# Will this change to a Trainium2 kernel pass its check?

The kernel runs 3 model parts in a row (loftr, citri, dsdec) on the 8 cores of one Trainium2 chip. It is written with Tile and Bass and kept as a source tree under src/, which a build step joins into one file. The check builds it, runs it in the instruction-level simulator with the race detector on, and compares the outputs with a reference. The source before the change passes.

## The change

~~~diff
--- a/src/citri/conv.py
+++ b/src/citri/conv.py
@@ -21,7 +21,7 @@
         at += m
     ready = (((k.pool, n.pool + 2),), ((k.pool, n.pool + 3), (k.dve, n.dve + 1)))
     return n._replace(dve=n.dve + 1, pool=n.pool + 5), ready
-def run(k, n, ready, half):
+def run(k, n, ready):
     nc, a = k.nc, k.a
     for s, b in enumerate(ORDER):
         for sem, value in ready[s // 4] if s % 4 == 0 else ():
@@ -31,8 +31,6 @@
         if s in (2, 5, 7):
             ins.then_inc(k.pe, 1)
             n = n._replace(pe=n.pe + 1)
-        if s == 4:
-            n = half(n)
     return n
 def parts(a, i):
     out, at, m = [], 0, (3, 3, 2)[i]
--- a/src/citri/gate.py
+++ b/src/citri/gate.py
@@ -26,7 +26,7 @@
     return n._replace(pe=n.pe + 1)
 def gather(k):
     exchange.broadcast(k.tc, (k.a.e2r[:], k.a.e2s[:], exchange.GATHER))
-def excite(k, n):
+def excite(k, n, more):
     nc, a = k.nc, k.a
     nc.vector.tensor_reduce(a.sq[:, 0:1], a.e2r[:, :, SQ], AX.X, OP.add).then_inc(k.dve, 1)
     nc.scalar.wait_ge(k.dve, n.dve + 1)
@@ -35,19 +35,20 @@
     for h in range(2):
         out = a.x3f[:].rearrange("p b (q h c) -> p h b q c", q=4, h=2)[:, h]
         nc.vector.tensor_tensor(out, parts[:, h, 0], parts[:, 1 - h, 1], OP.add).then_inc(k.dve, 1)
+    n, act = more(n._replace(act=n.act + 1, dve=n.dve + 3)), n.act + 1
     stream.wait(nc.tensor, k, WEX)
-    nc.tensor.wait_ge(k.act, n.act + 1)
+    nc.tensor.wait_ge(k.act, act)
     for o in range(8):
         ins = nc.tensor.matmul(a.f32(4)[:, o:o + 1], a.wex[:, o * 128:o * 128 + 128], a.sqb[:], start=True, stop=True)
     ins.then_inc(k.pe, 1)
     nc.vector.wait_ge(k.pe, n.pe + 1)
     nc.vector.tensor_tensor(a.gl[:, 1, :], a.f32(4)[:, 0:8], a.vc2[:, VEC["b_ex"]:VEC["b_ex"] + 8], OP.add).then_inc(k.dve, 1)
-    nc.scalar.wait_ge(k.dve, n.dve + 4)
+    nc.scalar.wait_ge(k.dve, n.dve + 1)
     nc.scalar.activation(out=a.gl[:, 1, :], in_=a.gl[:, 1, :], func=AF.Tanh, scale=0.5).then_inc(k.act, 1)
     nc.scalar.preload_act_table_set("natural_log_exp_and_others")
-    nc.vector.wait_ge(k.act, n.act + 2)
+    nc.vector.wait_ge(k.act, n.act + 1)
     nc.vector.scalar_tensor_tensor(a.gl[:, 2, :], a.gl[:, 1, :], 1.0, a.gl[:, 0, :], OP.add, OP.mult).then_inc(k.dve, 1)
-    return n._replace(pe=n.pe + 1, act=n.act + 2, dve=n.dve + 5)
+    return n._replace(pe=n.pe + 1, act=n.act + 1, dve=n.dve + 2)
 def forward(k, n):
     nc, a = k.nc, k.a
     x = a.e2r[:, :, X].rearrange("p r (b c) -> p b r c", b=4)
--- a/src/citri/norm.py
+++ b/src/citri/norm.py
@@ -1,26 +1,27 @@
 from src.citri import conv
 from src.citri.config import ORDER, VEC
 from src.common import consts, norms
-def run(k, n, pe, wait, filled, more):
+def run(k, n, pe, fill):
     nc, a = k.nc, k.a
     for i, (engine, copy, sem) in enumerate(((nc.scalar, nc.scalar.copy, k.act), (nc.vector, nc.vector.tensor_copy, k.dve), (nc.scalar, nc.scalar.copy, k.act))):
         engine.wait_ge(k.pe, pe - 2 + i)
         for src, b, c, m in conv.parts(a, i):
             copy(a.ub[:, b, c], src).then_inc(sem, 1)
-    n = n._replace(act=n.act + 4, dve=n.dve + 2)
-    consts.warm(k, 2, 8)
-    nc.tensor.wait_ge(k.act, n.act)
-    nc.tensor.wait_ge(k.dve, n.dve)
+    n = u = n._replace(act=n.act + 4, dve=n.dve + 2)
+    n = fill(0, n)
+    nc.tensor.wait_ge(k.act, u.act)
+    nc.tensor.wait_ge(k.dve, u.dve)
     n = norms.mean(k, n, a.ones10[:], 2, 128, [a.ub[:, b, :] for b in range(8)], a.mu2[:])
-    n = wait(n)
-    consts.warm(k, 6, 6)
+    n = fill(1, n)
     spans = (slice(0, 3), slice(3, 6), slice(6, 8))
     n = norms.center(k, n, [(src, a.c2[:, b, c], a.mu2[:, c], m) for i in range(3) for src, b, c, m in conv.parts(a, i)],
                      [(a.c2[:, s, :], a.c2q[:, s, :], 2 * i + 2) for i, s in enumerate(spans)])
-    n = filled(n)
-    n = norms.deviation(k, n, a.ones10[:], 3, 128, [(a.c2q[:, b, :], n.act - 2 + b // 3) for b in range(8)], a.eps[:, 1:2], a.rs3[:])
-    n = more(n)
-    return norms.scale(k, n, a.c2, a.rs3[:], a.h3, 128, a.vc2, [VEC["g_a"] + b for b in ORDER])
+    squares = n.act
+    n = fill(2, n)
+    n = norms.deviation(k, n, a.ones10[:], 3, 128, [(a.c2q[:, b, :], squares - 2 + b // 3) for b in range(8)], a.eps[:, 1:2], a.rs3[:])
+    act = n.act
+    n = fill(3, n)
+    return norms.scale(k, n, act, a.c2, a.rs3[:], a.h3, 128, a.vc2, [VEC["g_a"] + b for b in ORDER])
 def bias(k, n):
     k.nc.vector.wait_ge(k.act, n.act)
     bias = k.a.vc2[:, VEC["b_a"]:VEC["b_a"] + 8].rearrange("p (h q) -> p q h", h=2)
--- a/src/citri/plan.py
+++ b/src/citri/plan.py
@@ -1,8 +1,8 @@
 WUP, WDOWN, WSQ, WEX = 5, 7, 8, 16
 DENSE = (
-    "ones10 vc2 diag wup wdown wsq vr3 vc3 csb cs turn ub mu2 c2 c2q rs3 gb2 hid2 pat qs qpad whose "
+    "ones10 vc2 diag wup wdown wsq vr3 vc3 csb cs turn ub mu2 c2 c2q rs3 pat qs qpad whose "
 )
 PAIR = (
-    "ident brow pat y0o gb2 h3p hid2 vc2 wup wdown wsq ysb psend wgate wuk wukT lat3 lat4 rot wkv wex "
+    "brow pat y0o gb2 h3 h3p hid2 vc2 wup wdown wsq ysb psend wgate latT2 lat3 lat4 rot wkv wex "
 )
 
--- a/src/common/norms.py
+++ b/src/common/norms.py
@@ -25,9 +25,9 @@
     nc.scalar.wait_ge(k.act, n.act + 1)
     nc.scalar.activation(out=rstd, in_=rstd, func=AF.Exp, scale=-0.5).then_inc(k.act, 1)
     return n._replace(pe=n.pe + 1, act=n.act + 2)
-def scale(k, n, c, rstd, out, width, vectors, gains):
+def scale(k, n, act, c, rstd, out, width, vectors, gains):
     nc = k.nc
-    nc.vector.wait_ge(k.act, n.act)
+    nc.vector.wait_ge(k.act, act)
     for b, g in enumerate(gains):
         nc.vector.scalar_tensor_tensor(out[:, b, 0:width], c[:, b, :], vectors[:, g:g + 1], rstd, OP.mult, OP.mult).then_inc(k.dve, 1)
     return n._replace(dve=n.dve + len(gains))
--- a/src/dsdec/cache.py
+++ b/src/dsdec/cache.py
@@ -1,13 +1,14 @@
 from src.common import stream
 from src.dsdec.plan import LAT, ROT, WUK
 from src.common import transposes
-def keys(k, n, bank):
-    nc, a = k.nc, k.a
-    stream.wait(nc.tensor, k, WUK)
-    transposes.turn(k, bank, ((a.wuk[:, c, h, :], h * 512 + c * 128) for h in range(2) for c in range(4))).then_inc(k.pe, 1)
-    nc.vector.wait_ge(k.pe, n.pe + 1)
-    nc.vector.tensor_copy(a.wukT[:].rearrange("p h c -> p (h c)"), a.bf(bank)).then_inc(k.dve, 1)
-    return n._replace(pe=n.pe + 1, dve=n.dve + 1)
+def turn_keys(k, n, bank):
+    stream.wait(k.nc.tensor, k, WUK)
+    transposes.turn(k, bank, ((k.a.wuk[:, c, h, :], h * 512 + c * 128) for h in range(2) for c in range(4))).then_inc(k.pe, 1)
+    return n._replace(pe=n.pe + 1)
+def copy_keys(k, n, bank, pe):
+    k.nc.vector.wait_ge(k.pe, pe)
+    k.nc.vector.tensor_copy(k.a.wukT[:].rearrange("p h c -> p (h c)"), k.a.bf(bank)).then_inc(k.dve, 1)
+    return n._replace(dve=n.dve + 1)
 def turned(k, n, first, banks):
     for i, (*pair, act, dve) in enumerate(banks):
         for h in range(2):
--- a/src/dsdec/plan.py
+++ b/src/dsdec/plan.py
@@ -1,6 +1,6 @@
 LAT, WUK, WQ, ROT, WUV, WO, WGATE, WUP, WDOWN = (4, 10, 11, 13, 14, 17), 9, 12, 15, 18, 22, 23, 24, 25
 GATE = (
-    "ident ones5 eps e2r sq sqb vc2 gl wex x3f x3 x3q xg vc3 r3 r3c ones10 wq3 wkv qn qr turn wukT rot rotT lat3 lat4 lat5 latT3 latT4 latT5 wuv0 wuv1 wuv2 wdown hid2 precv yT y0o y1T "
+    "ident ones5 eps e2r sq sqb vc2 gl wex wuk x3f x3 x3q xg vc3 r3 r3c ones10 wq3 wkv qn qr turn wukT rot rotT lat3 lat4 lat5 latT3 latT4 latT5 wuv0 wuv1 wuv2 wdown hid2 precv yT y0o y1T "
 )
 ATTEND = (
     "ones5 ident eps qall qpad kvall latn lsq newg lrs vc3 krt turn latT0 latT1 latT2 latT3 latT4 latT5 rotT newT P smx sown snew dg PT whose pn PTn lat0 lat1 lat2 lat3 lat4 lat5 ctxT wuv0 wuv1 wuv2 "
--- a/src/loftr/mlp.py
+++ b/src/loftr/mlp.py
@@ -21,7 +21,7 @@
     n = filled(n)
     n = norms.deviation(k, n, a.ones5[:], 0, NP, [(a.c1q[:, b, :], n.act - 1 + b // 2) for b in range(4)], a.eps[:, 0:1], a.rs2[:])
     consts.warm(k, 1, 16)
-    return norms.scale(k, n, a.c1, a.rs2[:], a.h2, NP, a.vc1, [VEC["g_m"] + b for b in range(4)])
+    return norms.scale(k, n, n.act, a.c1, a.rs2[:], a.h2, NP, a.vc1, [VEC["g_m"] + b for b in range(4)])
 def bias(k, n):
     k.nc.vector.wait_ge(k.act, n.act)
     k.nc.vector.tensor_copy(k.a.h2[:, :, NP:NP + 1], k.a.vc1[:, VEC["b_m"]:VEC["b_m"] + 4].unsqueeze(2)).then_inc(k.dve, 1)
--- a/src/loftr/out.py
+++ b/src/loftr/out.py
@@ -1,17 +1,19 @@
 from src.citri.config import OWN_IN
 from src.common import transposes
 C = (150, 32)
-PIECES = ((OWN_IN[0], 3, 0, 0), (C, 4, 0, 0), (OWN_IN[1], 4, 512, 32))
+PIECES = ((OWN_IN[0], 4, 0, 0), (C, 5, 0, 0), (OWN_IN[1], 5, 512, 32))
 def turn(k, n):
-    for (first, m), bank, at, _ in PIECES:
+    for i, ((first, m), bank, at, _) in enumerate(PIECES):
         ins = transposes.turn(k, bank, ((k.a.y0c[:, b, first:first + m], at + b * 128) for b in range(4)))
-    ins.then_inc(k.pe, 1)
-    return n._replace(pe=n.pe + 1)
-def copy(k, n, pe, mark):
-    k.nc.vector.wait_ge(k.pe, pe)
-    for i, ((_, m), bank, at, row) in enumerate(PIECES):
-        k.nc.vector.tensor_copy(k.a.y0r[row:row + m, min(i, 1), :], k.a.bf(bank)[:m, at:at + 512]).then_inc(mark, 1)
-    return n
+        if i != 1:
+            ins.then_inc(k.pe, 1)
+    return n._replace(pe=n.pe + 2)
+def copy(k, n, pe, pieces):
+    for i in pieces:
+        (_, m), bank, at, row = PIECES[i]
+        k.nc.scalar.wait_ge(k.pe, pe - 1 + min(i, 1))
+        k.nc.scalar.copy(k.a.y0r[row:row + m, min(i, 1), :], k.a.bf(bank)[:m, at:at + 512]).then_inc(k.act, 1)
+    return n._replace(act=n.act + len(pieces))
 def stored(k, every, out):
     own = [(out[first:first + n, :], k.a.y0r[row:row + n, t, :]) for first, n, row, t in ((96, 116, 0, 0), (0, 12, 32, 1), (1024, 32, 0, 1))]
     return own + [(out[first:last, :], every[first:last, :]) for first, last in ((212, 1024), (12, 96), (1056, 1280))]
--- a/src/loftr/plan.py
+++ b/src/loftr/plan.py
@@ -4,6 +4,6 @@
     "csb "
 )
 DENSE = (
-    "ident e0 eps edge lat0 lat1 lat2 latT0 latT1 latT2 wuk wq3 sall sn sd qT neg mixT x brow wo x1b ones5 mu1 c1 c1q rs2 h2 gb1 vc1 wmup hid1 wmdown y0c y0o "
+    "ident e0 eps edge lat0 lat1 lat2 latT0 latT1 wuk wq3 sall sn sd qT neg mixT x brow wo x1b ones5 mu1 c1 c1q rs2 h2 gb1 vc1 wmup hid1 wmdown y0c y0o "
 )
 
--- a/src/schedule.py
+++ b/src/schedule.py
@@ -43,7 +43,7 @@
     return wait, lambda n: cache.copied(k, n, b, (bank,), before[0], alone=True)
 def second(k, n):
     a = k.a
-    with section(k, "dense", "01234567", plan1.DENSE + plan2.DENSE, ("h3", 1, "h3"), ("y0r", 3, "y0r")):
+    with section(k, "dense", "01234567", plan1.DENSE + plan2.DENSE, ("h3", 1, "h3"), ("y0r", 1, "y0r")):
         stream.behind(k, 1)
         n = vectors.columns(k, n)
         n = mlp.bias(k, n)
@@ -63,30 +63,41 @@
         stream.run(k, plan3.WUK, [load3.keys(k), *(load3.cache(k, b) for b in range(1, 3)), load3.queries(k)])
         down.bias(k)
         n, ready = conv.edges(k, n)
-        n = conv.run(k, n, ready, lambda n: out.copy(k, out.turn(k, n), n.pe + 1, k.mark.y0r))
+        n = conv.run(k, n, ready)
         c = n.pe
         n = vectors.blank(k, n)
-        pe, banks = [], ((6, 7, 0, 0),)
-        def more(n):
+        pe, one, two = [], ((4, 6, n.act + 5, 0),), []
+        def fill(i, n):
             pe.append(n.pe)
-            return cache.turned(k, n, 2, banks)
-        n = norm2.run(k, n, c, *between(k, 1, (4, 5, 0, 0)), more)
+            if i == 0:
+                return out.copy(k, out.turn(k, n), n.pe + 2, (0,))
+            if i == 1:
+                return cache.turned(k, n, 1, one)
+            if i == 2:
+                n = cache.copied(k, n, 1, one, pe[1], alone=True)
+                two.append((7, 4, 0, n.dve))
+                return n
+            k.nc.scalar.preload_act_table_set("gelu_apprx_tanh_and_others")
+            return out.copy(k, cache.turned(k, n, 2, two), pe[0] + 2, (1, 2))
+        n = norm2.run(k, n, c, fill)
         k.nc.vector.wait_ge(k.dve, n.dve)
         k.nc.vector.nop().then_inc(k.mark.h3, 1)
-        n, d = cache.copied(k, n, 2, banks, pe[0]), n.dve
-        n = u = up.run(k, n, True, d)
+        k.nc.scalar.wait_ge(k.act, n.act)
+        k.nc.scalar.nop().then_inc(k.mark.y0r, 1)
         close(k, n, "dense")
     k.tc.no_sync_barrier()
-    return n, [u.act - 3 + b for b in range(4)]
-def half(k, n, free):
-    with section(k, "pair", "0123", plan2.PAIR, ("gate", 3, "e2s", "45")):
+    return n, pe[3], two
+def half(k, n, pe, two):
+    with section(k, "pair", "01237", plan2.PAIR, ("gate", 3, "e2s", "45")):
         n = vectors.pad(k, n, k.a.wgate)
-        n = cache.keys(k, n, 4)
+        dve = n.dve
+        n = cache.copied(k, n, 2, two, pe)
+        n = up.run(k, n, True, dve)
         before = n.act
         stream.behind(k, 2)
         stream.run(k, plan3.LAT[3], [load3.cache(k, 3), load3.cache(k, 4), load3.rotary(k), load2.excite(k)])
         load3.latent(k)
-        n = up.run(k, n, False, free=free, between=down.rows(k, n, before))
+        n = up.run(k, n, False, free=[before - 3 + b for b in range(4)], between=down.rows(k, n, before))
         n = n._replace(pe=n.pe + 1)
         n = gate.sums(k, n, k.mark.gate)
         m, act = n, n.act
@@ -101,7 +112,8 @@
         stream.behind(k, 3)
         stream.run(k, plan3.LAT[5], load3.third(k))
         n = down.own(k, n, range(5))
-        n = gate.excite(k, n)
+        t = cache.turn_keys(k, n, 5)
+        n = gate.excite(k, t, lambda n: cache.copy_keys(k, n, 5, t.pe))
         n = w = down.own(k, n, range(5, 8))
         spots = ((2, 3, 0, 0),)
         n = cache.turned(k, n, 3, spots)
@@ -161,10 +173,10 @@
     n = first(k)
     state.gather(k)
     stream.release(k)
-    n, free = second(k, n)
+    n, *two = second(k, n)
     pair.norm(k)
     stream.release(k)
-    n = half(k, n, free)
+    n = half(k, n, *two)
     gate.gather(k)
     stream.release(k)
     pair.parts(k, n, lambda arm: rows.arm_sends(k, arm, out.places(k, k.y0), k.far.y0, k.sent.y0), k.y0[:, :], a.y0r[:])
~~~

## Review

The diff moves the latT2 cache.copied and the first up.run across the end of section dense in src/schedule.py; cache.turned and out.copy move within that section. How is second ordered before the change, which section arguments name tiles, banks and marks, and which calls follow the moved ones?

~~~text
$ cat -n src/schedule.py | sed -n '1,80p'
1	from src.citri import conv, down, gate, pair, up
2	from src.citri import load as load2
3	from src.citri import norm as norm2
4	from src.citri import out as out2
5	from src.citri import plan as plan2
6	from src.common import consts, rows, stream
7	from src.common.kernel import START
8	from src.common.sections import close, section, solo
9	from src.dsdec import cache, context, final, latent, scores, vectors, weights
10	from src.dsdec import down as down3
11	from src.dsdec import load as load3
12	from src.dsdec import mlp as mlp3
13	from src.dsdec import oproj as oproj3
14	from src.dsdec import plan as plan3
15	from src.dsdec import query as query3
16	from src.loftr import kv, load, mlp, norm, oproj, out, query, state
17	from src.loftr import plan as plan1
18	def first(k):
19	    with section(k, "state", "01234567", plan1.STATE, ("state", 4, "ssend")):
20	        load.start(k)
21	        n = consts.fixed(k, START)
22	        k.nc.tensor.wait_ge(k.dve, 1)
23	        consts.warm(k, 3, 60)
24	        n, ready = norm.run(k, n)
25	        n = p = kv.project(k, n, ready)
26	        consts.warm(k, 5, 12)
27	        n = kv.counts(k, n)
28	        n = kv.activate(k, n, p.pe)
29	        n = kv.state(k, n, k.mark.state)
30	        n = query.project(k, n)
31	        n = load2.taps(k, n)
32	        n = load2.columns(k, n)
33	        n = load.columns(k, n)
34	        n = consts.means(k, n)
35	        n = state.blank(k, n)
36	        close(k, n, "state")
37	    return n
38	def between(k, b, bank):
39	    before = []
40	    def wait(n):
41	        before.append(n.pe)
42	        return cache.turned(k, n, b, (bank,))
43	    return wait, lambda n: cache.copied(k, n, b, (bank,), before[0], alone=True)
44	def second(k, n):
45	    a = k.a
46	    with section(k, "dense", "01234567", plan1.DENSE + plan2.DENSE, ("h3", 1, "h3"), ("y0r", 3, "y0r")):
47	        stream.behind(k, 1)
48	        n = vectors.columns(k, n)
49	        n = mlp.bias(k, n)
50	        n = norm2.bias(k, n)
51	        n = conv.diagonals(k, n, range(8))
52	        n = down.begin(k, n)
53	        stream.run(k, plan1.WMUP, [*load.weights(k, "w_mup", "w_mdown"), load3.cache(k, 0)])
54	        consts.warm(k, 5, 30)
55	        n = state.total(k, n)
56	        n = query.mix(k, n)
57	        n = o = oproj.run(k, n)
58	        n = mlp.norm(k, n, *between(k, 0, (3, 4, 0, 0)))
59	        n = mlp.up(k, n)
60	        n = vectors.turn(k, n)
61	        n = mlp.down(k, n)
62	        stream.run(k, plan2.WUP, load2.second(k, o.pe))
63	        stream.run(k, plan3.WUK, [load3.keys(k), *(load3.cache(k, b) for b in range(1, 3)), load3.queries(k)])
64	        down.bias(k)
65	        n, ready = conv.edges(k, n)
66	        n = conv.run(k, n, ready, lambda n: out.copy(k, out.turn(k, n), n.pe + 1, k.mark.y0r))
67	        c = n.pe
68	        n = vectors.blank(k, n)
69	        pe, banks = [], ((6, 7, 0, 0),)
70	        def more(n):
71	            pe.append(n.pe)
72	            return cache.turned(k, n, 2, banks)
73	        n = norm2.run(k, n, c, *between(k, 1, (4, 5, 0, 0)), more)
74	        k.nc.vector.wait_ge(k.dve, n.dve)
75	        k.nc.vector.nop().then_inc(k.mark.h3, 1)
76	        n, d = cache.copied(k, n, 2, banks, pe[0]), n.dve
77	        n = u = up.run(k, n, True, d)
78	        close(k, n, "dense")
79	    k.tc.no_sync_barrier()
80	    return n, [u.act - 3 + b for b in range(4)]
~~~

In second, mark y0r is raised three times by out.copy and h3 once by a vector nop, and up.run with True is the last call before close in the dense section. From the half hunk of the diff: what stands in half after the moved calls, and which banks does the pair section have?

~~~text
$ cat -n src/schedule.py | sed -n '80,159p'
80	    return n, [u.act - 3 + b for b in range(4)]
81	def half(k, n, free):
82	    with section(k, "pair", "0123", plan2.PAIR, ("gate", 3, "e2s", "45")):
83	        n = vectors.pad(k, n, k.a.wgate)
84	        n = cache.keys(k, n, 4)
85	        before = n.act
86	        stream.behind(k, 2)
87	        stream.run(k, plan3.LAT[3], [load3.cache(k, 3), load3.cache(k, 4), load3.rotary(k), load2.excite(k)])
88	        load3.latent(k)
89	        n = up.run(k, n, False, free=free, between=down.rows(k, n, before))
90	        n = n._replace(pe=n.pe + 1)
91	        n = gate.sums(k, n, k.mark.gate)
92	        m, act = n, n.act
93	        n = down.partial(k, n, range(1), act)
94	        n = gate.squeeze(k, n, k.mark.gate)
95	        n = down.partial(k, n, range(1, 8), act)
96	        close(k, n, "pair")
97	    return n
98	def third(k, n):
99	    a = k.a
100	    with section(k, "gate", "01234567", plan3.GATE, ("kvs", 1, "kvs"), ("qs", 2, "qs"), ("y1r", 1, "y1r")):
101	        stream.behind(k, 3)
102	        stream.run(k, plan3.LAT[5], load3.third(k))
103	        n = down.own(k, n, range(5))
104	        n = gate.excite(k, n)
105	        n = w = down.own(k, n, range(5, 8))
106	        spots = ((2, 3, 0, 0),)
107	        n = cache.turned(k, n, 3, spots)
108	        consts.warm(k, 5, 6)
109	        n = gate.forward(k, n)
110	        n = f = query3.norm(k, n)
111	        n = c = cache.copied(k, n, 3, spots, w.pe, alone=True)
112	        n = h = down.scaled(k, n, w.pe)
113	        n = query3.project(k, n, f, (k.dve, c.dve), k.mark.kvs)
114	        n = query3.absorb(k, n, k.mark.qs)
115	        k.nc.tensor.wait_ge(k.mark.qs, 2)
116	        n = g = down.gated(k, n, h.act)
117	        n = cache.rotary(k, n, (1, 2, 3))
118	        consts.warm(k, 6, 10)
119	        n = cache.latents(k, n, 4, ((4, 0, 0), (5, 7, 0)))
120	        n = out2.turn(k, n, g.dve, k.mark.y1r)
121	        close(k, n, "gate")
122	    return n
123	def fourth(k, n):
124	    with section(k, "attend", "01234567", plan3.ATTEND, ("mixs", 1, "mixs")):
125	        stream.behind(k, 4)
126	        stream.run(k, plan3.WUV + 3, load3.fourth(k))
127	        t = latent.turn(k, n)
128	        n = p = scores.pack(k, t)
129	        n = final.blank(k, n)
130	        n = vectors.pad(k, n, k.a.wupg)
131	        n = g = latent.gains(k, n, t.pe)
132	        k.nc.tensor.wait_ge(k.act, p.act)
133	        k.nc.tensor.wait_ge(k.dve, p.dve)
134	        n = scores.past(k, n, 0, range(2))
135	        n = key = latent.sums(k, n)
136	        n = u = scores.past(k, n, 0, range(2, 5))
137	        n = weights.maximum(k, n, 0, u.pe)
138	        n = scores.new(k, n, key.dve)
139	        n = b = weights.bias(k, n, 0)
140	        n = e = weights.powers(k, n, 0, b.dve)
141	        n = v = scores.past(k, n, 1, range(5))
142	        n = f = weights.factors(k, n, 0, e.act)
143	        n = c = weights.turn(k, n, 0, f.dve)
144	        n = weights.maximum(k, n, 1, v.pe)
145	        n = b = weights.bias(k, n, 1)
146	        n = x = latent.back(k, n, key.dve)
147	        consts.warm(k, 7, 8)
148	        n = e = weights.powers(k, n, 1, b.dve)
149	        n = context.context(k, n, 0, (0, 1), ((k.act, c.act), (k.dve, x.dve)))
150	        n = f = weights.factors(k, n, 1, e.act)
151	        n = c = weights.turn(k, n, 1, f.dve)
152	        n = context.context(k, n, 0, (2, 3), ())
153	        n = context.context(k, n, 1, range(4), ((k.dve, c.dve),))
154	        n = context.copies(k, n, n.pe)
155	        n = context.mix(k, n, k.mark.mixs)
156	        consts.warm(k, 3, 24)
157	        close(k, n, "attend")
158	    return n
159	def run(k):
~~~

The pair section opens banks 0123 with gate arguments ending in 45, and cache.keys with bank 4 stood before up.run; in third, gate.excite runs between two down.own calls. From the diff's cache.turned and cache.copied: which waits and increments do they carry, and which engine copies to which tile?

~~~text
$ cat -n src/dsdec/cache.py | sed -n '1,60p'
1	from src.common import stream
2	from src.dsdec.plan import LAT, ROT, WUK
3	from src.common import transposes
4	def keys(k, n, bank):
5	    nc, a = k.nc, k.a
6	    stream.wait(nc.tensor, k, WUK)
7	    transposes.turn(k, bank, ((a.wuk[:, c, h, :], h * 512 + c * 128) for h in range(2) for c in range(4))).then_inc(k.pe, 1)
8	    nc.vector.wait_ge(k.pe, n.pe + 1)
9	    nc.vector.tensor_copy(a.wukT[:].rearrange("p h c -> p (h c)"), a.bf(bank)).then_inc(k.dve, 1)
10	    return n._replace(pe=n.pe + 1, dve=n.dve + 1)
11	def turned(k, n, first, banks):
12	    for i, (*pair, act, dve) in enumerate(banks):
13	        for h in range(2):
14	            k.nc.tensor.wait_ge(*((k.dve, dve) if h else (k.act, act)))
15	            if h == 0:
16	                stream.wait(k.nc.tensor, k, LAT[first + i])
17	            cols = [slice(128 * (2 * h + c), 128 * (2 * h + c) + 128) for c in range(2)]
18	            transposes.turn(k, pair[h], ((k.a.lat[first + i][:, j, cols[c]], c * 512 + j * 128) for c in range(2) for j in range(4))).then_inc(k.pe, 1)
19	    return n._replace(pe=n.pe + 2 * len(banks))
20	def copied(k, n, first, banks, pe, alone=False):
21	    nc = k.nc
22	    act, dve = (nc.scalar, nc.scalar.copy, k.act), (nc.vector, nc.vector.tensor_copy, k.dve)
23	    for i, (*pair, _, _) in enumerate(banks):
24	        for h, (engine, copy, sem) in enumerate((dve if alone else act, dve)):
25	            engine.wait_ge(k.pe, pe + 2 * i + h + 1)
26	            copy(k.a.latT[first + i][:, 2 * h:2 * h + 2, :].rearrange("p c s -> p (c s)"), k.a.bf(pair[h])).then_inc(sem, 1)
27	    m = len(banks)
28	    return n._replace(act=n.act + (0 if alone else m), dve=n.dve + (2 * m if alone else m))
29	def latents(k, n, first, banks):
30	    banks = [(x, y, n.act + left, n.dve + left) for x, y, left in banks]
31	    return copied(k, turned(k, n, first, banks), first, banks, n.pe)
32	def rotary(k, n, banks):
33	    nc, a = k.nc, k.a
34	    stream.wait(nc.tensor, k, ROT)
35	    for i in range(3):
36	        bank = a.bf(banks[i])
37	        transposes.turn(k, banks[i], ((a.rot[:, 2 * i + b, j, :], b * 512 + j * 128) for b in range(2) for j in range(4))).then_inc(k.pe, 1)
38	        engine, copy, sem = ((nc.scalar, nc.scalar.copy, k.act) if i == 1 else (nc.vector, nc.vector.tensor_copy, k.dve))
39	        engine.wait_ge(k.pe, n.pe + i + 1)
40	        copy(a.rotT[:, 2 * i:2 * i + 2, :].rearrange("p b s -> p (b s)"), bank[0:64, :]).then_inc(sem, 1)
41	    return n._replace(pe=n.pe + 3, act=n.act + 1, dve=n.dve + 2)
~~~

cache.turned makes tensor wait on k.act for the first bank and k.dve for the second; copied has vector or scalar wait on k.pe. Hazards named: bank 5 in third between the new copy_keys read and consts.warm(k, 5, 6); banks 4 to 7 in fill; free counts; placements of h3, latT2, wuk. From down.own and down.rows, what does tensor wait for there?

~~~text
$ cat -n src/citri/down.py | sed -n '1,80p'
1	from src.citri.config import NEXT, SUM, VEC
2	from src.citri.pair import HALF
3	from src.citri.plan import WDOWN
4	from src.common import stream
5	from src.common.gemm import block, product
6	from src.common.ops import AF, OP
7	W, BANK = 14, 5
8	def begin(k, n):
9	    a = k.a
10	    k.nc.gpsimd.memset(a.pat[:, 0:6], 1.0).then_inc(k.pool, 1)
11	    k.nc.gpsimd.memset(a.pat[:, 6:7], 128.0).then_inc(k.pool, 1)
12	    k.nc.gpsimd.memset(a.pat[:, 7:14], 0.0).then_inc(k.pool, 1)
13	    return n._replace(pool=n.pool + 3)
14	def bias(k):
15	    k.nc.sync.dma_start(out=k.a.brow[0:1, 0:2, :].rearrange("o i c -> o (i c)"), in_=k.ins["citri_b_down0"].rearrange("(o c) -> o c", o=1)).then_inc(k.small.bdown, 16)
16	def rows(k, n, act):
17	    nc, a = k.nc, k.a
18	    out = [a.f32(BANK)[:, o * W:o * W + W] for o in range(8)]
19	    def piece(i):
20	        nc.tensor.wait_ge(k.act, act + i + 1)
21	        for o in range(8):
22	            ins = nc.tensor.matmul(out[o], block(a.wdown, i, o), a.hid2[:, i, :, NEXT.start:SUM + 1:2], start=False, stop=i == 7, skip_group_check=True)
23	        return ins
24	    def between(o):
25	        if o == 0:
26	            stream.wait(nc.tensor, k, WDOWN)
27	            nc.tensor.wait_ge(k.small.bdown, 16)
28	            nc.tensor.wait_ge(k.act, act)
29	            for i in range(8):
30	                nc.tensor.matmul(out[i], a.brow[:, i // 4, i % 4 * 128:i % 4 * 128 + 128], a.pat[:], start=i == 0, stop=False, skip_group_check=True)
31	        elif o > 1:
32	            piece(o - 2)
33	        if o == 7:
34	            piece(6)
35	            piece(7).then_inc(k.pe, 1)
36	    return between
37	def partial(k, n, blocks, act):
38	    nc, a = k.nc, k.a
39	    for i, o in enumerate(blocks):
40	        out = a.f32(o % 4)[:, 0:128]
41	        if o >= 4:
42	            nc.tensor.wait_ge(k.act, act + o - 3)
43	        product(k, out, ((block(a.wdown, i, o), a.hid2[:, i, 1, 0:128]) for i in range(8))).then_inc(k.pe, 1)
44	        at = VEC["b_down"] + o
45	        nc.scalar.wait_ge(k.pe, n.pe + i + 1)
46	        nc.scalar.activation(out=a.psend[:, o, :], in_=out, func=AF.Identity, bias=a.vc2[:, at:at + 1]).then_inc(k.act, 1)
47	    return n._replace(pe=n.pe + len(blocks), act=n.act + len(blocks))
48	def own(k, n, blocks):
49	    for o in blocks:
50	        ins = product(k, k.a.f32(6 + o // 4)[:, o % 4 * 128:o % 4 * 128 + 128], ((block(k.a.wdown, i, o), k.a.hid2[:, i, 0, 0:128]) for i in range(8)))
51	        if o % 4 == 3:
52	            ins.then_inc(k.pe, 1)
53	            n = n._replace(pe=n.pe + 1)
54	    return n
55	def scaled(k, n, pe):
56	    for o in range(8):
57	        k.nc.scalar.wait_ge(k.pe, pe - 1 + o // 4)
58	        k.nc.scalar.mul(k.a.yT[:, o, :], k.a.f32(6 + o // 4)[:, o % 4 * 128:o % 4 * 128 + 128], k.a.gl[:, 2, o:o + 1]).then_inc(k.act, 1)
59	    return n._replace(act=n.act + 8)
60	def gated(k, n, act):
61	    nc, a = k.nc, k.a
62	    nc.vector.wait_ge(k.pair.parts, HALF)
63	    for o in range(8):
64	        nc.vector.scalar_tensor_tensor(a.y1T[:, o, :], a.precv[:, o, :], a.gl[:, 2, o:o + 1], a.y0o[:, o % 4, :], OP.mult, OP.add).then_inc(k.dve, 1)
65	    nc.vector.wait_ge(k.act, act)
66	    for h in range(2):
67	        s = slice(4 * h, 4 * h + 4)
68	        nc.vector.wait_ge(k.dve, n.dve + 4 * h + 4)
69	        nc.vector.tensor_tensor(a.y1T[:, s, :], a.y1T[:, s, :], a.yT[:, s, :], OP.add).then_inc(k.dve, 1)
70	    return n._replace(dve=n.dve + 10)
~~~

down.own holds no wait on tensor, and in down.rows tensor writes bank 5 after waits on k.act, with bias rows from brow. After gate.excite in third stand down.own, cache.turned with waits on zero, and consts.warm(k, 5, 6). In src/common/consts.py, what does consts.warm write, and does it wait for anything?

~~~text
$ cat -n src/common/consts.py | sed -n '1,40p'
1	import math
2	import concourse.bass as bass
3	import numpy as np
4	from src.common import transposes
5	from src.common.ops import AF, OP
6	from src.loftr.config import EPS, EPS_MIX, ROWS, SMALL
7	def fixed(k, n):
8	    nc, a = k.nc, k.a
9	    for t, v in ((a.ones5[:], 1 / 512), (a.brow[:], 0.0), (a.e0[:], 0.0)):
10	        nc.vector.memset(t, v).then_inc(k.dve, 1)
11	    nc.vector.wait_ge(k.dve, n.dve + 3)
12	    for t, v in ((a.e0[0:1, :], 1.0), *((a.eps[:, i:i + 1], v) for i, v in enumerate((EPS, EPS_MIX, EPS_MIX * SMALL, math.log(SMALL))))):
13	        nc.vector.memset(t, v).then_inc(k.dve, 1)
14	    nc.gpsimd.memset(a.ident[:], 0.0).then_inc(k.pool, 1)
15	    nc.gpsimd.wait_ge(k.pool, n.pool + 1)
16	    nc.gpsimd.affine_select(out=a.ident[:], in_=a.ident[:], compare_op=OP.not_equal, fill=1.0, base=0, pattern=[[-1, 128]], channel_multiplier=1).then_inc(k.pool, 1)
17	    return n._replace(dve=n.dve + 8, pool=n.pool + 2)
18	def means(k, n):
19	    for t, v in ((k.a.ones10[:], 1 / 1024), (k.a.ones11[:], 1 / 2048)):
20	        k.nc.vector.memset(t, v).then_inc(k.dve, 1)
21	    return n._replace(dve=n.dve + 2)
22	def warm(k, bank, count):
23	    for i in range(count):
24	        k.nc.tensor.matmul(k.a.f32(bank)[:, 0:128], k.a.ones5[:], k.a.ones5[:], start=True, stop=True)
25	def edges(k, engine, pid):
26	    table = np.ones((8, 128, 4), np.float32)
27	    own = np.zeros(256, np.float32)
28	    for first, count, before, after in ROWS:
29	        own[first + before:first + count - after] = 1
30	    table[:, :, 0], table[:, :, 1] = own[:128], own[128:]
31	    table[0, :, 2] = 0
32	    table[7, :, 3] = 0
33	    masks = k.nc.inline_tensor(table, name="masks")
34	    engine.dma_start(out=k.a.edge[:], in_=masks[bass.ds(pid, 1), :, :].rearrange("o p f -> (o p) f")).then_inc(k.small.edge, 16)
35	def rows(engine, sem, tile, vectors):
36	    at = 0
37	    for v in vectors:
38	        flat = v.rearrange("(r c) -> r c", c=128) if len(v.shape) == 1 else v.rearrange("j (b c) -> (j b) c", c=128)
39	        engine.dma_start(out=tile[at:at + flat.shape[0], :], in_=flat).then_inc(sem, 16)
40	        at += flat.shape[0]
~~~

consts.warm writes the first 128 float columns of its bank by tensor matmul with no wait, so bank 5 is guarded only by earlier waits on tensor. From the gate.py hunk: do the printed lines of gate.excite, and of sums and squeeze before it, make tensor wait for the vector copy in bank 5?

~~~text
$ cat -n src/citri/gate.py | sed -n '1,62p'
1	from src.citri.config import NEXT, VEC
2	from src.citri.down import BANK, W
3	from src.citri.plan import WEX, WSQ
4	from src.common import exchange, stream
5	from src.common.ops import AF, AX, OP, spread
6	from src.common.gemm import product
7	ROWS, X, SQ = slice(0, 96), slice(96, 120), 120
8	def sums(k, n, mark):
9	    nc, a = k.nc, k.a
10	    y = a.f32(BANK)[:, 0:8 * W].rearrange("p (b j c) -> p b j c", b=8, j=2)
11	    nc.gpsimd.wait_ge(k.pool, n.pool)
12	    nc.gpsimd.tensor_copy(a.e2s[:, X].rearrange("p (b c) -> p b c", b=4), a.y0o[:, :, NEXT]).then_inc(mark, 1)
13	    nc.vector.wait_ge(k.pe, n.pe)
14	    with nc.allow_low_precision(reason="sums of all positions as operands of PE"):
15	        nc.vector.tensor_reduce(a.ysb[:], y[:, :, :, 6], AX.X, OP.add).then_inc(k.dve, 1)
16	    nc.vector.tensor_copy(a.e2s[:, ROWS].rearrange("p (b j c) -> p b j c", b=8, j=2), y[:, :, :, 0:6]).then_inc(mark, 1)
17	    return n._replace(dve=n.dve + 1)
18	def squeeze(k, n, mark):
19	    nc, a = k.nc, k.a
20	    stream.wait(nc.tensor, k, WSQ)
21	    nc.tensor.wait_ge(k.dve, n.dve)
22	    out = a.f32(4)[:, 0:1]
23	    product(k, out, ((a.wsq[:, i, :], a.ysb[:, i:i + 1]) for i in range(8))).then_inc(k.pe, 1)
24	    nc.vector.wait_ge(k.pe, n.pe + 1)
25	    nc.vector.tensor_copy(a.e2s[:, SQ:SQ + 1], out).then_inc(mark, 1)
26	    return n._replace(pe=n.pe + 1)
27	def gather(k):
28	    exchange.broadcast(k.tc, (k.a.e2r[:], k.a.e2s[:], exchange.GATHER))
29	def excite(k, n):
30	    nc, a = k.nc, k.a
31	    nc.vector.tensor_reduce(a.sq[:, 0:1], a.e2r[:, :, SQ], AX.X, OP.add).then_inc(k.dve, 1)
32	    nc.scalar.wait_ge(k.dve, n.dve + 1)
33	    nc.scalar.activation(out=a.sqb[:], in_=a.sq[:, 0:1], func=AF.Relu, scale=1 / 1024, bias=a.vc2[:, VEC["b_sq"]:VEC["b_sq"] + 1]).then_inc(k.act, 1)
34	    parts = a.e2r[:, :, ROWS].rearrange("p (q h) (b j c) -> p h j b q c", h=2, b=8, j=2)
35	    for h in range(2):
36	        out = a.x3f[:].rearrange("p b (q h c) -> p h b q c", q=4, h=2)[:, h]
37	        nc.vector.tensor_tensor(out, parts[:, h, 0], parts[:, 1 - h, 1], OP.add).then_inc(k.dve, 1)
38	    stream.wait(nc.tensor, k, WEX)
39	    nc.tensor.wait_ge(k.act, n.act + 1)
40	    for o in range(8):
41	        ins = nc.tensor.matmul(a.f32(4)[:, o:o + 1], a.wex[:, o * 128:o * 128 + 128], a.sqb[:], start=True, stop=True)
42	    ins.then_inc(k.pe, 1)
43	    nc.vector.wait_ge(k.pe, n.pe + 1)
44	    nc.vector.tensor_tensor(a.gl[:, 1, :], a.f32(4)[:, 0:8], a.vc2[:, VEC["b_ex"]:VEC["b_ex"] + 8], OP.add).then_inc(k.dve, 1)
45	    nc.scalar.wait_ge(k.dve, n.dve + 4)
46	    nc.scalar.activation(out=a.gl[:, 1, :], in_=a.gl[:, 1, :], func=AF.Tanh, scale=0.5).then_inc(k.act, 1)
47	    nc.scalar.preload_act_table_set("natural_log_exp_and_others")
48	    nc.vector.wait_ge(k.act, n.act + 2)
49	    nc.vector.scalar_tensor_tensor(a.gl[:, 2, :], a.gl[:, 1, :], 1.0, a.gl[:, 0, :], OP.add, OP.mult).then_inc(k.dve, 1)
50	    return n._replace(pe=n.pe + 1, act=n.act + 2, dve=n.dve + 5)
51	def forward(k, n):
52	    nc, a = k.nc, k.a
53	    x = a.e2r[:, :, X].rearrange("p r (b c) -> p b r c", b=4)
54	    t = a.x3f[:].rearrange("p b (r c) -> p b r c", r=8)
55	    out = a.x3[:].rearrange("p b (r c) -> p b r c", r=8)
56	    nc.vector.wait_ge(k.dve, n.dve)
57	    nc.vector.tensor_tensor(a.x3f[:], a.x3f[:], spread(a.gl[:, 2, :], 2, 48), OP.mult).then_inc(k.dve, 1)
58	    nc.vector.wait_ge(k.dve, n.dve + 1)
59	    for h in range(2):
60	        nc.vector.tensor_tensor(out[:, 4 * h:4 * h + 4], t[:, 4 * h:4 * h + 4], x, OP.add).then_inc(k.dve, 1)
61	    return n._replace(dve=n.dve + 3)
~~~

In gate.excite tensor waits for WEX and for k.act n.act + 1, the scalar Relu at line 33, which waits only for the vector reduce at line 31; the new copy of bank 5 comes later on vector. Remaining guard in third: stream.wait in cache.turned. What does src/common/stream.py wait on, and what do its queues wait behind?

~~~text
$ cat -n src/common/stream.py | sed -n '1,60p'
1	from src.common.kernel import RING
2	def run(k, first, loads):
3	    sp = k.nc.sync
4	    for i, (out, src, credits) in enumerate(loads, first):
5	        if i >= RING:
6	            sp.wait_ge(k.ring[i % RING], 16 * (i // RING))
7	        for sem, value in credits:
8	            sp.wait_ge(sem, value)
9	        sp.dma_start(out=out, in_=src).then_inc(k.ring[i % RING], 16)
10	def landed(k, i):
11	    return k.ring[i % RING], 16 * (i // RING + 1)
12	def wait(engine, k, i):
13	    engine.wait_ge(*landed(k, i))
14	def release(k):
15	    k.tc.no_sync_barrier()
16	    k.nc.gpsimd.nop().then_inc(k.go, 1)
17	    k.tc.no_sync_barrier()
18	def behind(k, i):
19	    k.nc.sync.wait_ge(k.go, i)
~~~

stream.wait waits on a ring semaphore, raised by DMA loads; half starts plan3.LAT[3] before third, so waiting for that load does not order tensor behind the new copy. Next hazard, from the moved up.run call in the schedule hunk: which banks does up.run use, are banks 7 and 4 of cache.copied among them, and what do free and its fourth argument guard?

~~~text
$ cat -n src/citri/up.py | sed -n '1,50p'
1	from src.citri.config import ORDER, SUM, VEC
2	from src.citri.pair import HALF
3	from src.citri.plan import WUP
4	from src.common import stream
5	from src.common.gemm import block, product
6	from src.common.ops import AF, OP
7	def run(k, n, own, dve=0, free=(), between=None):
8	    nc, a = k.nc, k.a
9	    x, j, width = (a.h3, 0, 129) if own else (a.h3p, 1, 128)
10	    if not own:
11	        nc.tensor.wait_ge(k.pair.h3, HALF)
12	    for o in range(8):
13	        out = a.f32(o % 4)
14	        if o >= 4 or not own:
15	            nc.tensor.wait_ge(k.act, n.act + o - 3 if o >= 4 else free[o])
16	        ready = [[(k.dve, dve - 7 + i), stream.landed(k, WUP + b // 4)] if own and o == 0 else [] for i, b in enumerate(ORDER)]
17	        product(k, out[:, 0:width], ((block(a.wup, b, o), x[:, i, 0:width], *ready[i]) for i, b in enumerate(ORDER))).then_inc(k.pe, 1)
18	        if own:
19	            at = VEC["b_up"] + o
20	            nc.vector.wait_ge(k.pe, n.pe + o + 1)
21	            nc.vector.tensor_tensor(a.gb2[:, o:o + 1], out[:, 128:129], a.vc2[:, at:at + 1], OP.add).then_inc(k.dve, 1)
22	            nc.scalar.wait_ge(k.dve, n.dve + o + 1)
23	        nc.scalar.wait_ge(k.pe, n.pe + o + 1)
24	        with nc.allow_low_precision(reason="sums of 128 positions as operands of PE"):
25	            nc.scalar.activation(out=a.hid2[:, o, j, 0:128], in_=out[:, 0:128], func=AF.Gelu_apprx_tanh, bias=a.gb2[:, o:o + 1],
26	                                 accum_out=a.hid2[:, o, j, SUM:SUM + 1]).then_inc(k.act, 1)
27	        if between:
28	            between(o)
29	    return n._replace(pe=n.pe + 8, act=n.act + 8, dve=n.dve + (8 if own else 0))
~~~

up.run uses banks 0 to 3, waits h3 through dve - 7 + i, and free guards reuse of banks 0 to 3 for the second half; neither touches banks 4 or 7. Next hazard, from the plan hunks: where are wuk, wukT, latT2, h3 and gb2 placed, and is an offset given per tile?

~~~text
$ grep -rnE '\b(wuk|wukT|latT2|latT|gb2|h3|rotT|SECTIONS|no_sync_barrier)\b' src
src/citri/norm.py:23:    return norms.scale(k, n, a.c2, a.rs3[:], a.h3, 128, a.vc2, [VEC["g_a"] + b for b in ORDER])
src/citri/norm.py:27:    k.nc.vector.tensor_copy(k.a.h3[:, :, 128].rearrange("p (q h) -> p q h", h=2), bias).then_inc(k.dve, 1)
src/citri/plan.py:3:    "ones10 vc2 diag wup wdown wsq vr3 vc3 csb cs turn ub mu2 c2 c2q rs3 gb2 hid2 pat qs qpad whose "
src/citri/plan.py:6:    "ident brow pat y0o gb2 h3p hid2 vc2 wup wdown wsq ysb psend wgate wuk wukT lat3 lat4 rot wkv wex "
src/citri/up.py:9:    x, j, width = (a.h3, 0, 129) if own else (a.h3p, 1, 128)
src/citri/up.py:11:        nc.tensor.wait_ge(k.pair.h3, HALF)
src/citri/up.py:21:            nc.vector.tensor_tensor(a.gb2[:, o:o + 1], out[:, 128:129], a.vc2[:, at:at + 1], OP.add).then_inc(k.dve, 1)
src/citri/up.py:25:            nc.scalar.activation(out=a.hid2[:, o, j, 0:128], in_=out[:, 0:128], func=AF.Gelu_apprx_tanh, bias=a.gb2[:, o:o + 1],
src/citri/pair.py:5:    with solo(k, "pair", k.a.h3[:], k.a.h3p[:]):
src/citri/pair.py:6:        exchange.to_partner(k, ((k.mark.h3, 1),), k.a.h3p[:], k.a.h3[:], k.pair.h3, k.pair.credit)
src/citri/pair.py:8:    k.tc.no_sync_barrier()
src/citri/pair.py:13:    k.tc.no_sync_barrier()
src/schedule.py:46:    with section(k, "dense", "01234567", plan1.DENSE + plan2.DENSE, ("h3", 1, "h3"), ("y0r", 3, "y0r")):
src/schedule.py:75:        k.nc.vector.nop().then_inc(k.mark.h3, 1)
src/schedule.py:79:    k.tc.no_sync_barrier()
src/schedule.py:177:    k.tc.no_sync_barrier()
src/common/arena.py:30:    ("h3", [128, 8, 129], BF), ("gb2", [128, 8], F32), ("h3p", [128, 8, 129], BF),
src/common/arena.py:40:    ("y2T", [128, 16, 48], BF), *((f"y2r{q}", [48, 512], BF) for q in range(4)), ("rotT", [64, 6, 512], BF),
src/common/arena.py:55:W4 = [(f"latT{b}", [128, 4, 512], BF) for b in range(3)]
src/common/arena.py:57:DIAGB = [*((f"latT{b}", [128, 4, 512], BF) for b in range(3, 6)), ("wo3", [128, 16, 256], BF)]
src/common/arena.py:61:       ("wkv", [128, 16, 72], BF), ("wuk", [128, 4, 2, 128], BF), ("wukT", [128, 2, 512], BF)]
src/common/arena.py:96:        self.lat, self.latT, self.wuv = ([getattr(self, f"{name}{b}") for b in range(count)] for name, count in (("lat", 6), ("latT", 6), ("wuv", 4)))
src/common/stream.py:15:    k.tc.no_sync_barrier()
src/common/stream.py:17:    k.tc.no_sync_barrier()
src/common/rows.py:29:    k.tc.no_sync_barrier()
src/common/kernel.py:9:SECTIONS = "state dense pair gate attend project mlp final"
src/common/kernel.py:10:MARKS = "state gate kvs qs mixs os hid3 pair y0 y0r y1r h3 parts rows1 y1 out0 out1 out2 out3"
src/common/kernel.py:21:        self.small, self.fin, self.mark = sems("small", SMALL), sems("fin", SECTIONS), sems("mark", MARKS)
src/common/kernel.py:23:        self.pair = sems("pair", "credit h3 parts", fresh=True)
src/loftr/plan.py:7:    "ident e0 eps edge lat0 lat1 lat2 latT0 latT1 latT2 wuk wq3 sall sn sd qT neg mixT x brow wo x1b ones5 mu1 c1 c1q rs2 h2 gb1 vc1 wmup hid1 wmdown y0c y0o "
src/dsdec/query.py:52:            ins = nc.tensor.matmul(a.f32(5)[:, at:at + 48], a.wukT[:, h, c * 128:c * 128 + 128], a.qn[:, h, :], start=True, stop=True)
src/dsdec/plan.py:3:    "ident ones5 eps e2r sq sqb vc2 gl wex x3f x3 x3q xg vc3 r3 r3c ones10 wq3 wkv qn qr turn wukT rot rotT lat3 lat4 lat5 latT3 latT4 latT5 wuv0 wuv1 wuv2 wdown hid2 precv yT y0o y1T "
src/dsdec/plan.py:6:    "ones5 ident eps qall qpad kvall latn lsq newg lrs vc3 krt turn latT0 latT1 latT2 latT3 latT4 latT5 rotT newT P smx sown snew dg PT whose pn PTn lat0 lat1 lat2 lat3 lat4 lat5 ctxT wuv0 wuv1 wuv2 "
src/dsdec/cache.py:7:    transposes.turn(k, bank, ((a.wuk[:, c, h, :], h * 512 + c * 128) for h in range(2) for c in range(4))).then_inc(k.pe, 1)
src/dsdec/cache.py:9:    nc.vector.tensor_copy(a.wukT[:].rearrange("p h c -> p (h c)"), a.bf(bank)).then_inc(k.dve, 1)
src/dsdec/cache.py:26:            copy(k.a.latT[first + i][:, 2 * h:2 * h + 2, :].rearrange("p c s -> p (c s)"), k.a.bf(pair[h])).then_inc(sem, 1)
src/dsdec/cache.py:40:        copy(a.rotT[:, 2 * i:2 * i + 2, :].rearrange("p b s -> p (b s)"), bank[0:64, :]).then_inc(sem, 1)
src/dsdec/scores.py:18:            keys = a.latT[b][:, c, :] if c < 4 else a.rotT[:, b, :]
src/dsdec/load.py:8:    return k.a.wuk[:], k.ins["dsdec_w_uk"].rearrange("(b p) h e -> p b h e", p=128), ()
~~~

wuk, wukT and latT0 to latT2 stand in the groups of src/common/arena.py lines 55 to 61, while h3 and gb2 stand at line 30; offsets are not in those lines. Which tiles share bytes with wuk, wukT, latT2, h3 and y0r, and how does the arena lay out those groups?

~~~text
$ cat -n src/common/arena.py | sed -n '20,99p'
20	ACT1 = [
21	    ("x", [128, 2, 512], BF), ("xh", [128, 2, 512], BF), ("st1", [128, 2, 6], F32), ("mv1", [128, 2, 2], F32), ("rs1", [128, 2], F32),
22	    ("hT", [128, 4, 182], BF), ("neg", [128, 2, 512], F32), ("ek", [128, 2, 512], BF), ("kk", [128, 2, 512], BF), ("vv", [128, 2, 4, 129], BF),
23	    ("ssend", [128, 4, 65], BF), ("sall", [128, 8, 260], BF), ("sn", [128, 4, 128], BF), ("sd", [128, 4, 128], BF),
24	    ("qT", [128, 4, 182], BF), ("mixT", [128, 4, 182], BF), ("x1b", [128, 4, 182], BF), ("c1", [128, 4, 182], BF), ("c1q", [128, 4, 182], BF),
25	    ("mu1", [128, 182], F32), ("rs2", [128, 182], F32), ("h2", [128, 4, 183], BF), ("gb1", [128, 8], F32), ("hid1", [128, 8, 182], BF),
26	]
27	KEEP = [("y0c", [128, 4, 182], BF), ("y0o", [128, 4, 128], BF), ("y0r", [128, 2, 512], BF)]
28	ACT2 = [
29	    ("ub", [128, 8, 128], BF), ("c2", [128, 8, 128], BF), ("c2q", [128, 8, 128], BF), ("mu2", [128, 128], F32), ("rs3", [128, 128], F32),
30	    ("h3", [128, 8, 129], BF), ("gb2", [128, 8], F32), ("h3p", [128, 8, 129], BF),
31	    ("hid2", [128, 8, 2, 132], BF), ("pat", [128, 14], BF), ("precv", [128, 8, 128], BF), ("yT", [128, 8, 128], BF), ("ysb", [128, 8], BF),
32	    ("e2s", [128, 121], BF), ("e2r", [128, 8, 121], BF), ("sq", [128, 4], F32), ("sqb", [128, 1], BF), ("gl", [128, 3, 8], F32),
33	    ("y1T", [128, 8, 128], BF), ("y1r", [128, 1024], BF),
34	]
35	ACT3 = [
36	    ("x3f", [128, 8, 48], F32), ("x3", [128, 8, 48], BF), ("x3q", [128, 8, 48], BF), ("xg", [128, 16, 48], BF), ("r3", [128, 48], F32), ("r3c", [48, 1], F32),
37	    ("qn", [128, 2, 48], BF), ("qr", [64, 2, 48], BF), ("qs", [128, 8, 10, 6], BF), ("qall", [128, 8, 10, 6], BF), ("qpad", [128, 5, 6, 32], BF),
38	    ("kvs", [48, 72], BF), ("kvall", [6, 8, 72], BF), ("latn", [6, 512], BF), ("lsq", [128, 24], BF), ("newg", [128, 4, 6], F32), ("lrs", [128, 6], F32), ("krt", [64, 6], BF),
39	    ("newT", [128, 5, 6], BF), ("P", [96, 2, 512], BF), ("smx", [96, 2, 6], F32), ("sown", [96, 2, 3], F32), ("snew", [96, 2], F32), ("dg", [96, 2, 96], BF), ("PT", [128, 2, 4, 96], BF), ("pn", [96, 2, 6], BF), ("PTn", [6, 2, 96], BF), ("ctxT", [128, 4, 96], BF),
40	    ("y2T", [128, 16, 48], BF), *((f"y2r{q}", [48, 512], BF) for q in range(4)), ("rotT", [64, 6, 512], BF),
41	]
42	PSEND = [("psend", [128, 8, 128], BF)]
43	ACT3B = [
44	    ("mixs", [128, 16, 6], BF), ("mixall", [128, 8, 96], BF), ("os", [128, 2, 48], BF), ("oall", [128, 8, 96], BF),
45	    ("xn", [128, 16, 48], F32), ("xnq", [128, 16, 48], BF), ("xg2", [128, 16, 48], BF), ("r4", [128, 48], F32),
46	    ("gt", [128, 3, 48], F32), ("tt", [128, 3, 48], F32), ("ut", [128, 3, 48], F32), ("hid3", [128, 3, 48], BF), ("fs", [128, 96], BF),
47	]
48	W1 = [("wk", [128, 4, 512], BF), ("wv", [128, 4, 512], BF), ("wq", [128, 4, 512], BF), ("wo", [128, 4, 512], BF)]
49	W1B = [("wdown", [128, 8, 1024], BF)]
50	W1C = [("wupg", [128, 16, 384], BF)]
51	W2 = [("wmup", [128, 4, 1024], BF), ("wmdown", [128, 8, 512], BF)]
52	W2B = [("wgate", [128, 16, 384], BF), ("hidall", [128, 8, 144], BF), ("fall", [128, 8, 96], BF)]
53	W3 = [("wup", [128, 8, 1024], BF)]
54	W3B = [(f"wuv{b}", [128, 2048], BF) for b in range(4)]
55	W4 = [(f"latT{b}", [128, 4, 512], BF) for b in range(3)]
56	DIAG = [("diag", [128, 8, 11, 128], BF)]
57	DIAGB = [*((f"latT{b}", [128, 4, 512], BF) for b in range(3, 6)), ("wo3", [128, 16, 256], BF)]
58	LATE = [("wdown3", [128, 24, 256], BF)]
59	OWN = [("wq3", [128, 16, 384], BF), ("wsq", [128, 8, 128], BF), ("wex", [128, 1024], BF), *((f"lat{b}", [128, 4, 512], BF) for b in range(6)),
60	       ("rot", [128, 6, 4, 64], BF),
61	       ("wkv", [128, 16, 72], BF), ("wuk", [128, 4, 2, 128], BF), ("wukT", [128, 2, 512], BF)]
62	def plan():
63	    spots, marks = {}, {}
64	    def put(mark, base, items, room=None):
65	        got, end = lay(base, *items)
66	        assert room is None or end <= base + room, (mark, end - base, room)
67	        spots.update(got)
68	        marks[mark] = end
69	        return end
70	    a = put("const", BASE, CONST)
71	    b = max(put("act1", a, ACT1), put("act3", a, ACT3))
72	    c = put("keep", b, KEEP)
73	    d = put("act2", c, ACT2)
74	    put("psend", spots["c2"][0], PSEND, 2048)
75	    put("act3b", c, ACT3B, 12832)
76	    e = put("w1", d, W1)
77	    put("w1b", d, W1B, e - d)
78	    put("w1c", d, W1C, e - d)
79	    f = put("w2", e, W2)
80	    put("w2b", e, W2B, f - e)
81	    h = put("w3", f, W3)
82	    put("w3b", f, W3B, h - f)
83	    f = put("w4", h, W4)
84	    g = put("diag", f, DIAG)
85	    put("diagb", f, DIAGB, g - f)
86	    put("own", g, OWN)
87	    put("late", g, LATE, 12288)
88	    return spots, marks
89	class Arena:
90	    def __init__(self, nc):
91	        spots, marks = plan()
92	        0 and print({k: v - BASE for k, v in marks.items()}, "room", END - BASE)
93	        self.slab = nc.alloc_sbuf_tensor("slab", [128, (END - BASE) // 2 - 64], BF)
94	        for name, (offset, shape, dtype) in spots.items():
95	            setattr(self, name, nc.alloc_sbuf_tensor_at(name, shape, dtype, offset=offset))
96	        self.lat, self.latT, self.wuv = ([getattr(self, f"{name}{b}") for b in range(count)] for name, count in (("lat", 6), ("latT", 6), ("wuv", 4)))
97	        self.y2r = [getattr(self, f"y2r{q}") for q in range(4)]
98	        self.bank = [nc.alloc_psum_tensor(f"bank{i}", [128, 512], F32) for i in range(BANKS)]
99	    def pick(self, names, banks=""):
~~~

wuk, wukT and latT2 lie in groups own and w4; late covers 12288 bytes from g, the size of wq3 (16 × 384 × 2), short of wuk, and h3 lies past c2, so psend misses it. Next hazard, from the schedule hunk: mark y0r falls from 3 to 1; where is it keyed, and on which value?

~~~text
$ grep -rnE 'y0r|getattr\(|self\.conv|def parts|f32\((bank|[0-9i+ %]+)\)|f32\(.*bank' src
src/citri/gate.py:22:    out = a.f32(4)[:, 0:1]
src/citri/gate.py:41:        ins = nc.tensor.matmul(a.f32(4)[:, o:o + 1], a.wex[:, o * 128:o * 128 + 128], a.sqb[:], start=True, stop=True)
src/citri/gate.py:44:    nc.vector.tensor_tensor(a.gl[:, 1, :], a.f32(4)[:, 0:8], a.vc2[:, VEC["b_ex"]:VEC["b_ex"] + 8], OP.add).then_inc(k.dve, 1)
src/citri/conv.py:37:def parts(a, i):
src/citri/pair.py:9:def parts(k, n, more, *tensors):
src/schedule.py:46:    with section(k, "dense", "01234567", plan1.DENSE + plan2.DENSE, ("h3", 1, "h3"), ("y0r", 3, "y0r")):
src/schedule.py:66:        n = conv.run(k, n, ready, lambda n: out.copy(k, out.turn(k, n), n.pe + 1, k.mark.y0r))
src/schedule.py:170:    pair.parts(k, n, lambda arm: rows.arm_sends(k, arm, out.places(k, k.y0), k.far.y0, k.sent.y0), k.y0[:, :], a.y0r[:])
src/common/arena.py:27:KEEP = [("y0c", [128, 4, 182], BF), ("y0o", [128, 4, 128], BF), ("y0r", [128, 2, 512], BF)]
src/common/arena.py:96:        self.lat, self.latT, self.wuv = ([getattr(self, f"{name}{b}") for b in range(count)] for name, count in (("lat", 6), ("latT", 6), ("wuv", 4)))
src/common/arena.py:97:        self.y2r = [getattr(self, f"y2r{q}") for q in range(4)]
src/common/arena.py:100:        return [getattr(self, n)[:] for n in names.split()] + [self.bank[int(b)][:] for b in banks]
src/common/sections.py:3:    done = {(getattr(k.fin, name), CLOSERS): k.a.pick(names, banks)} | {(getattr(k.mark, m), value): k.a.pick(*what) for m, value, *what in ready}
src/common/sections.py:6:    return k.tc.tile_critical(name=mark, done={(getattr(k.mark, mark), 1): list(tensors)})
src/common/sections.py:10:        engine.nop().then_inc(getattr(k.fin, name), 1)
src/common/consts.py:24:        k.nc.tensor.matmul(k.a.f32(bank)[:, 0:128], k.a.ones5[:], k.a.ones5[:], start=True, stop=True)
src/common/norms.py:5:    out = k.a.f32(bank)[:, 0:width]
src/common/norms.py:21:    out = k.a.f32(bank)[:, 0:width]
src/common/kernel.py:10:MARKS = "state gate kvs qs mixs os hid3 pair y0 y0r y1r h3 parts rows1 y1 out0 out1 out2 out3"
src/loftr/query.py:34:                ins = nc.tensor.matmul(a.f32(bank + h)[:, (g % 2) * NP:(g % 2) * NP + NP], w[:, g, :], a.qT[:, g, :], start=True, stop=True)
src/loftr/kv.py:9:            out = a.f32(banks[t])[:m, :]
src/loftr/state.py:12:    out = a.f32(0)[:, 0:260]
src/loftr/out.py:13:        k.nc.vector.tensor_copy(k.a.y0r[row:row + m, min(i, 1), :], k.a.bf(bank)[:m, at:at + 512]).then_inc(mark, 1)
src/loftr/out.py:16:    own = [(out[first:first + n, :], k.a.y0r[row:row + n, t, :]) for first, n, row, t in ((96, 116, 0, 0), (0, 12, 32, 1), (1024, 32, 0, 1))]
src/loftr/out.py:19:    return [[(every[96 + 116 * r:212 + 116 * r, :], k.a.y0r[0:116, 0, :]), (every[12 * r:12 * r + 12, :], k.a.y0r[32:44, 1, :]),
src/loftr/out.py:20:               (every[1024 + 32 * r:1056 + 32 * r, :], k.a.y0r[0:32, 1, :])] for r in range(8)]
src/build.py:52:            if ours and (n not in self.tree.body or getattr(n, "level", 0)):
src/build.py:85:        at = f"{path_of(self.name)}:{getattr(n, 'lineno', 0)}"
src/build.py:116:            outer = [*a.defaults, *filter(None, a.kw_defaults), *getattr(n, "decorator_list", ())]
src/build.py:117:            outer += [x for x in (*(y.annotation for y in args), getattr(n, "returns", None)) if x]
src/dsdec/latent.py:21:    product(k, a.f32(1)[:, 0:6], ((a.ones5[:], a.lsq[:, c * 6:c * 6 + 6]) for c in range(4))).then_inc(k.pe, 1)
src/dsdec/latent.py:23:    nc.tensor.matmul(a.f32(2)[0:64, 0:6], a.turn[:], a.krt[:], start=True, stop=True).then_inc(k.pe, 1)
src/dsdec/latent.py:25:    nc.scalar.activation(out=a.lrs[:], in_=a.f32(1)[:, 0:6], func=AF.Ln, bias=a.eps[:, 1:2]).then_inc(k.act, 1)
src/dsdec/latent.py:29:    nc.vector.tensor_copy(a.newT[0:64, 4, :], a.f32(2)[0:64, 0:6]).then_inc(k.dve, 1)
src/dsdec/down.py:10:        ins = product(k, a.f32(4)[:, i * 48:i * 48 + 48], ((block(a.wdown3, 3 * r + o, i)[0:p], a.hidall[0:p, r, o * 48:o * 48 + 48]) for r, o, p in rows))
src/dsdec/down.py:13:    nc.vector.tensor_copy(a.fs[:], a.f32(4)[:, 0:96]).then_inc(k.dve, 1)
src/dsdec/query.py:15:    product(k, a.f32(5)[:, 0:48], ((a.ones10[:], a.x3q[:, b, :]) for b in range(8))).then_inc(k.pe, 1)
src/dsdec/query.py:16:    product(k, a.f32(0)[0:48, 0:1], ((a.x3q[:, b, :], a.ones10[:, 0:1]) for b in range(8))).then_inc(k.pe, 1)
src/dsdec/query.py:17:    for i, (out, src, m) in enumerate(((a.r3[:], a.f32(5)[:, 0:48], 128), (a.r3c[:], a.f32(0)[0:48, 0:1], 48))):
src/dsdec/query.py:25:    q, r, kv = a.f32(1)[:, 0:96], a.f32(2)[0:64, 0:96], a.f32(3)[0:48, 0:72]
(53 lines in all)
~~~

src/common/sections.py line 3 keys the section's named tiles and banks on its fin semaphore at CLOSERS, and the tiles of each ready entry on that entry's mark and value; the schedule hunk sets y0r to 1 beside one nop, so the counts agree. Last hazard to settle is bank 5 in third, which passes through product and transposes.turn on tensor: do the wait_ge lines in src/common include one that those helpers add on their own?

~~~text
$ grep -rnE 'wait_ge|def (product|turn|block|section|close|deviation|center|mean|wait|warm)' src/common
src/common/sections.py:2:def section(k, name, banks, names, *ready):
src/common/sections.py:7:def close(k, n, name):
src/common/sections.py:9:        engine.wait_ge(sem, count)
src/common/gemm.py:1:def product(k, out, pieces, start=True, stop=True, shared=False):
src/common/gemm.py:5:            k.nc.tensor.wait_ge(sem, value)
src/common/gemm.py:8:def block(w, i, o, size=128):
src/common/stream.py:6:            sp.wait_ge(k.ring[i % RING], 16 * (i // RING))
src/common/stream.py:8:            sp.wait_ge(sem, value)
src/common/stream.py:12:def wait(engine, k, i):
src/common/stream.py:13:    engine.wait_ge(*landed(k, i))
src/common/stream.py:19:    k.nc.sync.wait_ge(k.go, i)
src/common/rows.py:7:            pool.wait_ge(sem, value)
src/common/rows.py:16:            k.nc.gpsimd.wait_ge(sem, engines(arm) * count)
src/common/rows.py:20:    sp.wait_ge(far, arrivals(count))
src/common/consts.py:11:    nc.vector.wait_ge(k.dve, n.dve + 3)
src/common/consts.py:15:    nc.gpsimd.wait_ge(k.pool, n.pool + 1)
src/common/consts.py:18:def means(k, n):
src/common/consts.py:22:def warm(k, bank, count):
src/common/consts.py:41:def turn(k, n, rows, count, bank, out):
src/common/consts.py:44:    nc.scalar.wait_ge(k.pe, n.pe + 1)
src/common/transposes.py:1:def turn(k, bank, pieces):
src/common/exchange.py:16:            pool.wait_ge(sem, value)
src/common/softmax.py:3:    k.nc.vector.wait_ge(k.pe, pe)
src/common/softmax.py:7:    k.nc.vector.wait_ge(k.dve, n.dve)
src/common/softmax.py:12:    act.wait_ge(k.dve, dve)
src/common/softmax.py:18:    v.wait_ge(k.act, act)
src/common/softmax.py:20:    v.wait_ge(k.dve, n.dve + 1)
src/common/softmax.py:22:    v.wait_ge(k.dve, n.dve + 2)
src/common/norms.py:3:def mean(k, n, ones, bank, width, rounded, mu):
src/common/norms.py:7:    nc.scalar.wait_ge(k.pe, n.pe + 1)
src/common/norms.py:10:def center(k, n, parts, squares):
src/common/norms.py:12:    nc.vector.wait_ge(k.act, n.act)
src/common/norms.py:16:        nc.scalar.wait_ge(k.dve, n.dve + after)
src/common/norms.py:19:def deviation(k, n, ones, bank, width, squares, eps, rstd):
src/common/norms.py:23:    nc.scalar.wait_ge(k.pe, n.pe + 1)
src/common/norms.py:25:    nc.scalar.wait_ge(k.act, n.act + 1)
src/common/norms.py:30:    nc.vector.wait_ge(k.act, n.act)
~~~

src/common/gemm.py line 5 has tensor wait for passed semaphore values, down.own passes none, and transposes.py shows no wait_ge. Closed: y0r count, free counts, wuk, latT2 and h3 placement. Open: earlier readers of banks 4 and 5 before fill(0), because conv.py and mlp.py were not read. Does the check report the unguarded bank 5 in third?

## Verdict

1. The change moves the latT2 copies and the first up.run into half, delays the y0r pieces, and turns wuk in third through bank 5 instead of bank 4 in half.
2. Closed: up.run (up.py:12-17) uses banks 0 to 3 and waits h3 by dve - 7 + i; free = before - 3 + b names its last four Gelu increments. Bank 4 in squeeze is written after tensor waits for n.dve (gate.py:21), later on vector than the latT2 copy. The mark y0r is 1 in the section and raised by one nop after a wait for n.act. wuk and latT2 have bytes of their own (arena.py:55-61); late ends with wq3.
3. Before, cache.keys read bank 4 on vector in half, and squeeze's wait on k.dve ordered the next tensor write.
4. Now copy_keys reads bank 5 on vector in third. Behind turn_keys, tensor waits for WEX and k.act n.act + 1 (gate.py:38-39). That Relu follows only the reduce at line 31, which precedes copy_keys on vector. down.own (48-54) passes no waits, cache.turned waits for act 0, dve 0 and LAT[3], a load started in half, and consts.warm(k, 5, 6) then writes bank 5 with no wait (consts.py:22-24).
5. Nothing orders that write behind the copy_keys read: a data race weighs most. Earlier readers of banks 4 and 5 before fill(0) in second stay open.

Forecast: data race.

## The check

~~~text
tile_stack_loftr_citri_dsdec.py: 49 modules, 1671 lines
E   concourse.bass_interp.WorkerRaceCondition: Worker process crashed during simulation: 1 (exit code 1), 2 (exit code 1), 4 (exit code 1), 5 (exit code 1), 6 (exit code 1), 7 (exit code 1), 8 (exit code 1)
E   Worker 1 raised bass_rust.PsumBankConflict: PSUM bank conflict (core 0): PE WRITE(bank5) and the earlier DVE READ(bank5) both use PSUM bank 5, partitions 0-31, and nothing orders them: the earlier instruction is DVE instruction #102 and engine PE is only synchronized with DVE instructions through #99. Two engines may not access one 2048-byte PSUM bank within the same 32-partition quadrant at the same time, reads included and whether or not their bytes overlap (here partitions 0-127 on DVE and 0-127 on PE): the bank is one single-ported RAM per partition and the hardware does not arbitrate. On trn2 the NEFF runs to completion and NRT reports TRAINIUM_NC_ERROR_TYPE_PSUM_COLLISION (NRT_EXEC_COMPLETED_WITH_ERR, code 1004), a colliding read can return corrupted data and a colliding Activation or DVE write is mostly dropped; measured for every pairing of a PE write, an Activation read or write and a DVE read or write in one block, clean across quadrants and across banks. Order the two with a semaphore wait, or put them on different banks. (neuron-cc's scheduler fences such pairs, in a 
E   Prior Instruction I-3201 : DVE TensorCopy wait:S[mark_gate]>=3 out=[dt.bfloat16@timed_kernel/wukT_245_set:[[1024, 128], [1, 1024]]] in=[dt.bfloat16@bank5_set:[[1024, 128], [1, 1024]]]  update:S[at_dve]++1 layer=timed_kernel
E   Current Instruction I-3262 :  PE Matmult out=[dt.float32@bank5_set:[[512, 128], [1, 128]]] in=[dt.bfloat16@timed_kernel/ones5_95_set:[[128, 128], [1, 128]], dt.bfloat16@timed_kernel/ones5_95_set:[[128, 128], [1, 128]]] start_tensor_calc=True stop_tensor_calc=True tile_size=(128, 128) tile_position=(0, 0)  layer=timed_kernel
E   Prior READ AP: PhysicalAccessPattern(ap=[[1024, 128], [1, 1024]], offset=0, dtype=dt.bfloat16, dynamic_ap_info=None, memref='bank5', memsetref='bank5_set', shape_register=None, bass_ap=None)
E   Current WRITE AP: PhysicalAccessPattern(ap=[[512, 128], [1, 128]], offset=0, dtype=dt.float32, dynamic_ap_info=None, memref='bank5', memsetref='bank5_set', shape_register=None, bass_ap=None)
E   Prior Instruction Traceback:
E     File "test_sim_stack_loftr_citri_dsdec.py", line 1161, in test_tile_stack_loftr_citri_dsdec
E       _rtest()
E     File "test_sim_stack_loftr_citri_dsdec.py", line 867, in test_tile_stack_loftr_citri_dsdec
E       _ret = tile_stack_loftr_citri_dsdec_kernel(tc, ins, outs)
E     File "src/main.py:9, in tile_stack_loftr_citri_dsdec_kernel
E       schedule__run(common_kernel__Kernel(tc, ins, outs))
E     File "src/schedule.py:183, in schedule__run
E       n = schedule__third(k, n)
E     File "src/schedule.py:116, in schedule__third
E       n = citri_gate__excite(k, t, lambda n: dsdec_cache__copy_keys(k, n, 5, t.pe))
E     File "src/citri/gate.py:38, in citri_gate__excite
E       n, act = more(n._replace(act=n.act + 1, dve=n.dve + 3)), n.act + 1
E     File "src/schedule.py:116, in <lambda>
E       n = citri_gate__excite(k, t, lambda n: dsdec_cache__copy_keys(k, n, 5, t.pe))
E     File "src/dsdec/cache.py:10, in dsdec_cache__copy_keys
E       k.nc.vector.tensor_copy(k.a.wukT[:].rearrange("p h c -> p (h c)"), k.a.bf(bank)).then_inc(k.dve, 1)
E   Current Instruction Traceback:
E     File "test_sim_stack_loftr_citri_dsdec.py", line 1161, in test_tile_stack_loftr_citri_dsdec
E       _rtest()
E     File "test_sim_stack_loftr_citri_dsdec.py", line 867, in test_tile_stack_loftr_citri_dsdec
E       _ret = tile_stack_loftr_citri_dsdec_kernel(tc, ins, outs)
E     File "src/main.py:9, in tile_stack_loftr_citri_dsdec_kernel
E       schedule__run(common_kernel__Kernel(tc, ins, outs))
E     File "src/schedule.py:183, in schedule__run
E       n = schedule__third(k, n)
E     File "src/schedule.py:120, in schedule__third
E       common_consts__warm(k, 5, 6)
E     File "src/common/consts.py:24, in common_consts__warm
E       k.nc.tensor.matmul(k.a.f32(bank)[:, 0:128], k.a.ones5[:], k.a.ones5[:], start=True, stop=True)
E   (The other workers' errors are in this exception's `raised`, and on stderr.)
1 failed
~~~

## Finding the cause

The check reports a PsumBankConflict: the vector copy of copy_keys reads bank 5 while the consts.warm matmul writes it, tensor being ordered only through DVE instruction 99, not 102. From the printed f32(5) and f32(0) lines of src/dsdec/query.py: which banks does tensor write after consts.warm, and behind which waits?

~~~text
$ cat -n src/dsdec/query.py | sed -n '1,62p'
1	from src.common import exchange, stream
2	from src.common.ops import AF, OP, spread
3	from src.dsdec.config import VEC
4	from src.dsdec.plan import WQ
5	from src.common.gemm import product
6	def norm(k, n):
7	    nc, a = k.nc, k.a
8	    nc.scalar.wait_ge(k.dve, n.dve)
9	    nc.scalar.activation(out=a.x3q[:], in_=a.x3[:], func=AF.Square).then_inc(k.act, 1)
10	    nc.vector.wait_ge(k.dve, n.dve)
11	    for i in range(2):
12	        g = a.vc3[:, VEC["g_a"] + 8 * i:VEC["g_a"] + 8 * i + 8]
13	        nc.vector.tensor_tensor(a.xg[:, 8 * i:8 * i + 8, :], a.x3[:], spread(g, 2, 48), OP.mult).then_inc(k.dve, 1)
14	    nc.tensor.wait_ge(k.act, n.act + 1)
15	    product(k, a.f32(5)[:, 0:48], ((a.ones10[:], a.x3q[:, b, :]) for b in range(8))).then_inc(k.pe, 1)
16	    product(k, a.f32(0)[0:48, 0:1], ((a.x3q[:, b, :], a.ones10[:, 0:1]) for b in range(8))).then_inc(k.pe, 1)
17	    for i, (out, src, m) in enumerate(((a.r3[:], a.f32(5)[:, 0:48], 128), (a.r3c[:], a.f32(0)[0:48, 0:1], 48))):
18	        nc.scalar.wait_ge(k.pe, n.pe + i + 1)
19	        nc.scalar.activation(out=out, in_=src, func=AF.Ln, bias=a.eps[:m, 1:2]).then_inc(k.act, 1)
20	        nc.scalar.wait_ge(k.act, n.act + 2 * i + 2)
21	        nc.scalar.activation(out=out, in_=out, func=AF.Exp, scale=-0.5).then_inc(k.act, 1)
22	    return n._replace(pe=n.pe + 2, act=n.act + 5, dve=n.dve + 2)
23	def project(k, n, factor, left, mark):
24	    nc, a = k.nc, k.a
25	    q, r, kv = a.f32(1)[:, 0:96], a.f32(2)[0:64, 0:96], a.f32(3)[0:48, 0:72]
26	    stream.wait(nc.tensor, k, WQ)
27	    for out, at, m in ((q, 0, 128), (r, 128, 64)):
28	        if m == 64:
29	            nc.tensor.wait_ge(*left)
30	        for h in range(2):
31	            c = slice(h * 192 + at, h * 192 + at + m)
32	            ready = [[(k.dve, factor.dve - 1 + i // 8)] if i % 8 == 0 else [] for i in range(16)]
33	            ins = product(k, out[:, h * 48:h * 48 + 48], ((a.wq3[:, i, c], a.xg[:, i, :], *ready[i]) for i in range(16)))
34	        ins.then_inc(k.pe, 1)
35	    nc.tensor.wait_ge(k.small.latent, 16)
36	    product(k, kv, ((a.xg[:, i, :], a.wkv[:, i, :]) for i in range(16))).then_inc(k.pe, 1)
37	    nc.vector.wait_ge(k.act, factor.act - 2)
38	    for i, (out, src, m) in enumerate(((a.qn, q, 128), (a.qr, r, 64))):
39	        nc.vector.wait_ge(k.pe, n.pe + i + 1)
40	        nc.vector.tensor_tensor(out[:], src.rearrange("p (h t) -> p h t", h=2), spread(a.r3[0:m, :], 1, 2), OP.mult).then_inc(k.dve, 1)
41	    nc.scalar.wait_ge(k.act, factor.act)
42	    nc.scalar.wait_ge(k.pe, n.pe + 3)
43	    nc.scalar.activation(out=a.kvs[:], in_=kv, func=AF.Copy, scale=a.r3c[:, 0:1]).then_inc(mark, 1)
44	    return n._replace(pe=n.pe + 3, dve=n.dve + 2)
45	def absorb(k, n, mark):
46	    nc, a = k.nc, k.a
47	    nc.tensor.wait_ge(k.act, n.act)
48	    nc.tensor.wait_ge(k.dve, n.dve - 1)
49	    for c in range(4):
50	        for h in range(2):
51	            at = (2 * c + h) * 48
52	            ins = nc.tensor.matmul(a.f32(5)[:, at:at + 48], a.wukT[:, h, c * 128:c * 128 + 128], a.qn[:, h, :], start=True, stop=True)
53	    ins.then_inc(k.pe, 1)
54	    nc.tensor.wait_ge(k.dve, n.dve)
55	    nc.tensor.matmul(a.f32(0)[0:64, 0:96], a.turn[:], a.qr[:].rearrange("p h t -> p (h t)"), start=True, stop=True).then_inc(k.pe, 1)
56	    nc.scalar.wait_ge(k.pe, n.pe + 1)
57	    qs = a.qs[:].rearrange("p s i b -> p i s b")
58	    nc.scalar.copy(qs[:, 0:8], a.f32(5)[:, 0:384].rearrange("p (i s b) -> p i s b", i=8, s=8)).then_inc(mark, 1)
59	    nc.vector.wait_ge(k.pe, n.pe + 2)
60	    nc.vector.tensor_copy(qs[0:64, 8:10], a.f32(0)[0:64, 0:96].rearrange("p (i s b) -> p i s b", i=2, s=8)).then_inc(mark, 1)
61	    return n._replace(pe=n.pe + 2)
62	def scatter(k):
~~~

Tensor writes bank 5 at line 15 after a k.act wait on the Square, which waits for k.dve past copy_keys, and bank 0 at line 16. A warm on bank 0 in place of bank 5 is a candidate. Does check.log show what the other workers raise?

~~~text
$ grep -rnE 'raised |PsumBankConflict: |SemaphoreRace|RaceCondition' check.log
422:E   concourse.bass_interp.WorkerRaceCondition: Worker process crashed during simulation: 1 (exit code 1), 2 (exit code 1), 4 (exit code 1), 5 (exit code 1), 6 (exit code 1), 7 (exit code 1), 8 (exit code 1)
423:E   Worker 1 raised bass_rust.PsumBankConflict: PSUM bank conflict (core 0): PE WRITE(bank5) and the earlier DVE READ(bank5) both use PSUM bank 5, partitions 0-31, and nothing orders them: the earlier instruction is DVE instruction #102 and engine PE is only synchronized with DVE instructions through #99. Two engin
~~~

Bank 0 is written next by the query.norm product at line 16. down.partial in half wrote banks 0 to 3 for scalar reads, so a warm on bank 0 needs an order behind those reads, such as the section border. Which engines does close wait for in src/common/sections.py before the banks pass on to the gate section?

~~~text
$ cat -n src/common/sections.py | sed -n '1,20p'
1	CLOSERS = 4
2	def section(k, name, banks, names, *ready):
3	    done = {(getattr(k.fin, name), CLOSERS): k.a.pick(names, banks)} | {(getattr(k.mark, m), value): k.a.pick(*what) for m, value, *what in ready}
4	    return k.tc.tile_critical(name=name, done=done)
5	def solo(k, mark, *tensors):
6	    return k.tc.tile_critical(name=mark, done={(getattr(k.mark, mark), 1): list(tensors)})
7	def close(k, n, name):
8	    for engine, sem, count in ((k.nc.tensor, k.pe, n.pe), (k.nc.scalar, k.act, n.act), (k.nc.vector, k.dve, n.dve), (k.nc.gpsimd, k.pool, n.pool)):
9	        engine.wait_ge(sem, count)
10	        engine.nop().then_inc(getattr(k.fin, name), 1)
~~~

The grep shows one PsumBankConflict message in check.log, worker 1's, on the bank 5 write and read; those of the other workers are not shown. Per src/common/sections.py lines 7 to 10, close waits for tensor, scalar, vector and gpsimd counts, so the pair section's scalar reads of bank 0 end before its fin semaphore reaches CLOSERS, the value on which line 3 keys the section's banks. Does the kernel pass once the warm matmuls in third write bank 0?

The check raises PsumBankConflict: the DVE TensorCopy of copy_keys (src/dsdec/cache.py:10) reads bank 5 into wukT while the tensor Matmult of consts.warm(k, 5, 6) (src/schedule.py:120) writes bank 5, and tensor is ordered only through DVE instruction 99, before that copy at 102. After turn_keys, tensor waits in excite for the scalar Relu, which depends only on the first vector reduce; down.own and cache.turned add no later vector wait, so warm can overtake the copy. The change set this off by putting turn_keys(k, n, 5) into third, where warm already used bank 5. Bank 0 has no pending reader there: close settled down.partial's scalar reads, and query.norm writes bank 0 next on the same tensor queue.

~~~diff
--- a/src/schedule.py
+++ b/src/schedule.py
@@ -117,7 +117,7 @@
         n = w = down.own(k, n, range(5, 8))
         spots = ((2, 3, 0, 0),)
         n = cache.turned(k, n, 3, spots)
-        consts.warm(k, 5, 6)
+        consts.warm(k, 0, 6)
         n = gate.forward(k, n)
         n = f = query3.norm(k, n)
         n = c = cache.copied(k, n, 3, spots, w.pe, alone=True)
~~~

The kernel likely passes: the warm matmuls write bank 0 without a pending reader, and the next write of bank 5, in query.norm, follows a k.act wait on a Square that itself waits for k.dve past copy_keys. The remaining risk is a hazard later in the run that the stop hid.

~~~text
tile_stack_loftr_citri_dsdec.py: 49 modules, 1671 lines
Relative error of output 0 in the simulator: 2.717e-03
Relative error of output 1 in the simulator: 4.004e-03
Relative error of output 2 in the simulator: 4.576e-03
1 passed
~~~

## Why

The change moved the transpose of wuk into third, on bank 5. In src/dsdec/cache.py, copy_keys has vector read that bank into wukT; later in third, consts.warm(k, 5, 6) has tensor write it. Behind turn_keys, tensor's wait on k.act in gate.excite reaches the Relu, whose wait on k.dve reaches the first vector reduce but not the copy; down.own and cache.turned add no wait for the copy. The check raised PsumBankConflict: tensor was synchronized with DVE instructions through 99, and the copy was 102. With only the warm bank changed from 5 to 0, the kernel passed; no added wait was tried.

To carry away: the wukT copy held where tensor's next write of its bank came behind a wait reaching that copy (squeeze before the change, query.norm in the passing version), and failed where the unguarded warm came first.

Read before the verdict: src/schedule.py:1-80, src/schedule.py:80-159, src/dsdec/cache.py:1-60, src/citri/down.py:1-80, src/common/consts.py:1-40, src/citri/gate.py:1-62, src/common/stream.py:1-60, src/citri/up.py:1-50, src/common/arena.py:20-99.
